# Will this change to a Trainium2 kernel pass its check?

The kernel runs 3 model parts in a row (electra, cnx2, lstm) on the 8 cores of one Trainium2 chip. It is written with Tile and Bass and kept as a source tree under src/, which a build step joins into one file. The check builds it, runs it in the instruction-level simulator with the race detector on, and compares the outputs with a reference. The source before the change passes.

## The change

~~~diff
--- a/src/cnx2/output.py
+++ b/src/cnx2/output.py
@@ -1,10 +1,12 @@
+from src.common.order import after
 from src.common.types import BF16, P
 from src.cnx2.config import CT, D, T
 TILES = T // P
 def rows(k, i):
-    x, y, ps = k.sb("l_xT"), k.sb(f"c_y{i % 2}"), k.ps(6 + i % 2, [P, D], BF16, "y1")
+    x, y, ps = k.sb("l_xT"), k.sb(f"c_y{i}"), k.ps(6 + i % 2, [P, D], BF16, "y1")
     for t in range(CT):
         k.nc.tensor.transpose(ps[:, t * P : (t + 1) * P], x[:, t, i * P : (i + 1) * P], k.sb("ident")[:, :])
     k.nc.scalar.copy(y[:], ps[:])
-    k.nc.sync.dma_start(out=k.outs[1][i * P : (i + 1) * P, :], in_=y[:])
+def store(k, i, gate):
+    after(k, k.nc.sync.dma_start(out=k.outs[1][i * P : (i + 1) * P, :], in_=k.sb(f"c_y{i}")[:]), gate, "between exchanges")
 
--- a/src/cnx2/plan.py
+++ b/src/cnx2/plan.py
@@ -35,7 +35,7 @@
 SPANS = [
     Span("c_mask", (P, WIDE), F32, "begin", "c0_sum"),
     Span("c_yT", (P, CT, OWN), BF16, "c1_sum", "l_recur"),
-    *[Span(f"c_y{i}", (P, D), BF16, "l_recur", "l_recur") for i in range(2)],
+    *[Span(f"c_y{i}", (P, D), BF16, "l_recur", "l_recur") for i in range(T // P)],
     *block_spans(0),
     *block_spans(1),
 ]
--- a/src/electra/attention.py
+++ b/src/electra/attention.py
@@ -49,7 +49,8 @@
         if i + 1 < NT:
             normalize(k, i + 1)
         if i:
-            spin(k, 6 + i % 2, 1)
+            if i + 1 < NT:
+                spin(k, 6 + i % 2, 1)
             mix(k, i - 1)
     windows(k)
 
--- a/src/electra/qkv.py
+++ b/src/electra/qkv.py
@@ -16,7 +16,7 @@
         c = slice(h * HALF, (h + 1) * HALF)
         pairs = [(w[:, t, :], xT[:, t, c]) for t in range(KT)] + [(row[:, : 2 * E], ones[:1, :HALF])]
         group(k, qk[:, h, :HALF], pairs)
-        spin(k, 7, 2)
+        spin(k, 7, 4)
         nc.vector.tensor_single_scalar(k.sb("e_qT")[:, c], qk[:E, h, :HALF], SCALE, ALU.mult)
         nc.scalar.activation(k.sb("e_kT")[:, c], qk[E:, h, :HALF], ACT.Copy)
 def values(k):
--- a/src/lstm/plan.py
+++ b/src/lstm/plan.py
@@ -6,7 +6,7 @@
 from src.lstm.config import B, CH, CT, CU, FM, FS, GATES, H, HS, HT, IN, KR, KT, PARTS, POS, Q, ROWS, STEPS, T, ZW
 COLS = Columns("l", dict(b_mup=FM, g_m=HT, b_m=HT), "c0_conv", "l_begin", "l_out")
 RAW = (("e_ffn", "c0_conv"), ("c0_up", "c0_down"), ("c1_conv", "c1_conv"), ("c1_up", "c1_down"))
-SETS = 2
+SETS = 3
 def part_spans(c):
     l = f"l{c}_"
     return [
@@ -29,10 +29,10 @@
     *[Span(f"l_wback{r}_raw", (P, GATES, HS), BF16, *RAW[2 + r // 6]) for r in range(KR)],
     *[Span(f"l_win{t}", (P, CH, GATES, CU), BF16, RAW[t // 6][1], "l_recur") for t in range(KT)],
     *[Span(f"l_wback{r}", (P, CH, GATES, CU), BF16, RAW[2 + r // 6][1], "l_recur") for r in range(KR)],
-    Span("l_bin_raw", (1, GATES, HS), BF16, "c1_down", "l_begin"),
+    Span("l_bin_raw", (1, GATES, HS), BF16, "c0_conv", "l_begin"),
     Span("l_bin", (1, CH, GATES, CU), BF16, "l_begin", "l_recur"),
-    Span("l_h0", (B, H), BF16, "c1_down", "l_begin"),
-    Span("l_c0", (P, HS), BF16, "c1_down", "l_begin"),
+    Span("l_h0", (B, H), BF16, "c0_conv", "l_begin"),
+    Span("l_c0", (P, HS), BF16, "c0_conv", "l_begin"),
     Span("l_off", (P, 1), F32, "c0_conv", "c1_up"),
     Span("l_iota", (P, CT, HS), F32, "c0_up", "c1_up"),
     Span("l_sel", (P, CT, HS), BF16, "c1_up", "l_out"),
@@ -44,8 +44,8 @@
     *[Span(f"l_t{i}", (P, 3, CU), F32, "l_begin", "l_recur") for i in range(2)],
     *[Span(f"l_hb{i}", (P, CU), BF16, "l_begin", "l_recur") for i in range(2)],
     *[Span(f"l_hs{i}", (CU, P), BF16, "l_begin", "l_recur") for i in range(2)],
-    Span("l_wo", (P, KR, HS), BF16, "c1_down", "l_out"),
-    Span("l_brow", (1, HS + H), BF16, "c1_down", "l_out"),
+    Span("l_wo", (P, KR, HS), BF16, "c0_down", "l_out"),
+    Span("l_brow", (1, HS + H), BF16, "c0_conv", "l_out"),
     *[Span(f"l_wmup{t}", (P, 3, FS), BF16, "c0_conv", "l_out") for t in range(HT // 3)],
     *[Span(f"l_wmdown{m}", (P, H), BF16, "c0_down", "l_out") for m in range(FM)],
     Span("l_pick", (ROWS, Q), BF16, "begin", "l_out"),
--- a/src/lstm/recur.py
+++ b/src/lstm/recur.py
@@ -1,18 +1,21 @@
+from src.common.warm import spin
 from src.lstm.cell import update
 from src.lstm.config import B, CH, CU, STEPS
 from src.lstm.gates import Gates
+REST = 4
 AHEAD = 6
 def first_gates(k):
     got = k.sb("l_xg")
     gates = Gates(k, 0, lambda t: got[:, 0, t, :B])
     gates.state(stop=False)
     return gates
-def run(k, now, between):
+def run(k, now, arrived, between):
     h, x = k.sb("l_h"), k.sb("l_xT")
     for step in range(STEPS):
         slot = h[:, step + 1].rearrange("p (a j) b -> p a (j b)", j=CH)
         with k.exchange.open(slot, stream="state") as port:
             now.state() if step else now.inputs(stop=True)
+            arrived(step)
             then = None
             if step + 1 < STEPS:
                 rows = slice((step + 1) * B, (step + 2) * B)
@@ -23,4 +26,5 @@
                 then.inputs()
             now = then
         between(step)
+        spin(k, 7, REST)
 
--- a/src/lstm/tail.py
+++ b/src/lstm/tail.py
@@ -11,49 +11,50 @@
     def turn(self, c):
         with norm.open_turn(self.k, c) as port:
             norm.turn(self.k, c, port)
+    def arrived(self, step):
+        if 0 < step <= c_output.TILES:
+            c_output.store(self.k, step - 1, self.k.stream.gate())
     def between(self, step):
         k = self.k
         if step < c_output.TILES:
             c_output.rows(k, step)
-        if step == 3:
+        elif step == 3:
             self.open_proj(0)
         elif step == 4:
             self.close_proj(0)
         elif step == 5:
             norm.normalize(k, 0)
+            self.open_proj(1)
         elif step == 6:
             self.turn(0)
         elif step == 7:
             mlp.up(k, 0, (0, 1))
         elif step == 8:
             mlp.up(k, 0, (2,))
-            self.open_proj(1)
+            self.close_proj(1)
         elif step == 9:
-            self.close_proj(1)
-            mlp.partial(k, 0, (0,))
+            norm.normalize(k, 1)
+            mlp.partial(k, 0)
         elif step == 10:
-            norm.normalize(k, 1)
-            mlp.partial(k, 0, (1, 2))
             with mlp.open_down(k, 0) as port:
                 mlp.scatter(k, 0, port)
+            self.turn(1)
+            self.open_proj(2)
         elif step == 11:
-            self.open_proj(2)
-            norm.turned(k, 1)
+            mlp.up(k, 1)
     def rest(self):
         k = self.k
-        with norm.open_turn(k, 1) as port:
-            norm.gather(k, 1, port)
-        output.rows(k, 0)
         self.close_proj(2)
         with norm.open_turn(k, 2) as port:
-            mlp.up(k, 1)
+            mlp.partial(k, 1)
+            spin(k, 2, 3)
             norm.normalize(k, 2)
-            mlp.partial(k, 1, (0,))
             norm.turn(k, 2, port)
-        mlp.partial(k, 1, (1, 2))
         with mlp.open_down(k, 1) as port:
             mlp.scatter(k, 1, port)
-        opened, src = output.open_send(k, range(1), "out0", behind=plan.of(k, 2, "nTa")[:1, 0, 0, :1])
+        output.rows(k, 0)
+        output.rows(k, 1)
+        opened, src = output.open_send(k, range(2), "out0", behind=plan.of(k, 2, "nTa")[:1, 0, 0, :1])
         with opened as send:
             send([src])
         with mlp.open_down(k, 2) as port:
@@ -61,13 +62,12 @@
             mlp.partial(k, 2)
             mlp.scatter(k, 2, port)
         output.store(k, 0)
-        output.rows(k, 1)
+        output.store(k, 1)
         banks = output.open_rows(k, 2)
-        opened, src = output.open_send(k, range(1, 3), "out1")
+        opened, src = output.open_send(k, range(2, 3), "out1")
         with opened as send:
-            spin(k, 2, 6)
+            spin(k, 2, 8)
             output.close_rows(k, 2, banks)
             send([src])
-        output.store(k, 1)
         output.store(k, 2)
 
--- a/src/schedule.py
+++ b/src/schedule.py
@@ -50,16 +50,16 @@
     conv.take(k)
 LOADS = {
     "begin": (
-        lambda k, g: [l_plan.load_up(k, g, i) for i in range(4)],
-        lambda k, g: [l_plan.load_offset(k, g), l_plan.load_state(k, g, range(6))],
+        lambda k, g: [l_plan.load_offset(k, g), l_plan.load_small(k, g), *(l_plan.load_up(k, g, i) for i in range(4))],
+        lambda k, g: l_plan.load_state(k, g, range(6)),
     ),
     "up": (
         lambda k, g: l_plan.load_input(k, g, range(6, 12)),
         lambda k, g: l_plan.load_state(k, g, range(6, 12)),
     ),
     "down": (
-        lambda k, g: [l_plan.load_down(k, g, m) for m in range(3)],
-        lambda k, g: [l_plan.load_small(k, g), l_plan.load_proj(k, g)],
+        lambda k, g: [l_plan.load_proj(k, g), *(l_plan.load_down(k, g, m) for m in range(3))],
+        lambda k, g: None,
     ),
 }
 def block(k, b):
@@ -119,7 +119,7 @@
     spin(k, 6, 5)
     begin.take_input(k)
     tail = Tail(k)
-    recur.run(k, gates, tail.between)
+    recur.run(k, gates, tail.arrived, tail.between)
     k.stage("l_out")
     tail.rest()
 def run(k):
~~~

## Review

The diff changes SETS from 2 to 3 and moves the first stage of l_wo, l_brow, l_bin_raw, l_h0 and l_c0 in src/lstm/plan.py. From that hunk: which tiles depend on SETS, what stages do they live in, and how does the loader load_small gate its transfers?

~~~text
$ cat -n src/lstm/plan.py | sed -n '1,80p'
1	import concourse.bass as bass
2	import numpy as np
3	from src.common.arena import Span
4	from src.common.params import Columns
5	from src.common.types import BF16, CORES, F32, P
6	from src.lstm.config import B, CH, CT, CU, FM, FS, GATES, H, HS, HT, IN, KR, KT, PARTS, POS, Q, ROWS, STEPS, T, ZW
7	COLS = Columns("l", dict(b_mup=FM, g_m=HT, b_m=HT), "c0_conv", "l_begin", "l_out")
8	RAW = (("e_ffn", "c0_conv"), ("c0_up", "c0_down"), ("c1_conv", "c1_conv"), ("c1_up", "c1_down"))
9	SETS = 2
10	def part_spans(c):
11	    l = f"l{c}_"
12	    return [
13	        Span(l + "z", (ROWS, ZW), F32, "l_recur", "l_out"),
14	        Span(l + "zr", (Q, CORES, ZW), F32, "l_recur", "l_out"),
15	        Span(l + "mv", (Q, 4), F32, "l_recur", "l_out"),
16	        Span(l + "n", (Q, H), BF16, "l_recur", "l_out"),
17	        Span(l + "nT", (P, HT, Q), BF16, "l_recur", "l_out"),
18	        Span(l + "nTa", (P, CORES, HT, Q), BF16, "l_recur", "l_out"),
19	        Span(l + "hid", (P, FM, ROWS), BF16, "l_recur", "l_out"),
20	        Span(l + "ys", (ROWS, H), BF16, "l_recur", "l_out"),
21	        Span(l + "yr", (ROWS, H), BF16, "l_recur", "l_out"),
22	    ]
23	def stream(c):
24	    return f"rows{c % SETS}"
25	def of(k, c, name):
26	    return k.sb(f"l{c % SETS}_{name}")
27	SPANS = [
28	    *[Span(f"l_win{t}_raw", (P, GATES, HS), BF16, *RAW[t // 6]) for t in range(KT)],
29	    *[Span(f"l_wback{r}_raw", (P, GATES, HS), BF16, *RAW[2 + r // 6]) for r in range(KR)],
30	    *[Span(f"l_win{t}", (P, CH, GATES, CU), BF16, RAW[t // 6][1], "l_recur") for t in range(KT)],
31	    *[Span(f"l_wback{r}", (P, CH, GATES, CU), BF16, RAW[2 + r // 6][1], "l_recur") for r in range(KR)],
32	    Span("l_bin_raw", (1, GATES, HS), BF16, "c1_down", "l_begin"),
33	    Span("l_bin", (1, CH, GATES, CU), BF16, "l_begin", "l_recur"),
34	    Span("l_h0", (B, H), BF16, "c1_down", "l_begin"),
35	    Span("l_c0", (P, HS), BF16, "c1_down", "l_begin"),
36	    Span("l_off", (P, 1), F32, "c0_conv", "c1_up"),
37	    Span("l_iota", (P, CT, HS), F32, "c0_up", "c1_up"),
38	    Span("l_sel", (P, CT, HS), BF16, "c1_up", "l_out"),
39	    Span("l_c", (P, CU), F32, "l_begin", "l_recur"),
40	    Span("l_xg", (P, CORES, CT, POS), BF16, "c1_down", "l_recur"),
41	    Span("l_xT", (P, CT, T), BF16, "l_begin", "l_out"),
42	    Span("l_h", (P, STEPS + 1, KR, B), BF16, "c1_sum", "l_out"),
43	    *[Span(f"l_s{i}", (P, GATES, CU), F32, "l_begin", "l_recur") for i in range(2)],
44	    *[Span(f"l_t{i}", (P, 3, CU), F32, "l_begin", "l_recur") for i in range(2)],
45	    *[Span(f"l_hb{i}", (P, CU), BF16, "l_begin", "l_recur") for i in range(2)],
46	    *[Span(f"l_hs{i}", (CU, P), BF16, "l_begin", "l_recur") for i in range(2)],
47	    Span("l_wo", (P, KR, HS), BF16, "c1_down", "l_out"),
48	    Span("l_brow", (1, HS + H), BF16, "c1_down", "l_out"),
49	    *[Span(f"l_wmup{t}", (P, 3, FS), BF16, "c0_conv", "l_out") for t in range(HT // 3)],
50	    *[Span(f"l_wmdown{m}", (P, H), BF16, "c0_down", "l_out") for m in range(FM)],
51	    Span("l_pick", (ROWS, Q), BF16, "begin", "l_out"),
52	    Span("l_y", (ROWS, PARTS, H), BF16, "begin", "l_out"),
53	    *COLS.spans,
54	    *[s for c in range(SETS) for s in part_spans(c)],
55	]
56	def specs(all8):
57	    return {
58	        "lstm_w_o": (None, all8),
59	        "lstm_b_o": (all8,),
60	        "lstm_w_mup": (None, all8),
61	        "lstm_b_mup": (all8,),
62	        "lstm_w_mdown": (all8, None),
63	    }
64	def load_input(k, gate, tiles):
65	    w = k.ins["lstm_w_in"][:, :].rearrange("(t p) (g n) -> p t g n", p=P, g=GATES)
66	    for t in tiles:
67	        win = k.sb(f"l_win{t}_raw")
68	        k.stream.load(win, [(win[:], w[:, t, :, bass.ds(k.pid * HS, HS)])], gate=gate)
69	def load_state(k, gate, tiles):
70	    w = k.ins["lstm_w_back"][:, :].rearrange("(p r) (g n) -> p r g n", p=P, g=GATES)
71	    for r in tiles:
72	        wback = k.sb(f"l_wback{r}_raw")
73	        k.stream.load(wback, [(wback[:], w[:, r, :, bass.ds(k.pid * HS, HS)])], gate=gate)
74	def load_small(k, gate):
75	    i, ld, mine = k.ins, k.stream.load, bass.ds(k.pid * HS, HS)
76	    b, h0, c0, row = (k.sb("l_" + x) for x in ("bin_raw", "h0", "c0", "brow"))
77	    ld(b, [(b[:], i["lstm_b_in"][:].rearrange("(o g n) -> o g n", o=1, g=GATES)[:, :, mine])], gate=gate)
78	    ld(h0, [(h0[:], i["lstm_h0"][:, :])], gate=gate)
79	    ld(c0, [(c0[B * j : B * (j + 1), :], i["lstm_c0"][:, mine]) for j in range(4)], gate=gate)
80	    vec = lambda name: i[name][:].rearrange("(o n) -> o n", o=1)
~~~

Part tiles l{c}_* and the stream name rows{c} both take c modulo SETS (lines 23 to 26), and every loader uses k.stream.load with the given gate. The names of stream() and of() lead on: where is each stream name declared, and where are banks, gates and named exchanges taken in src/?

~~~text
$ grep -rnE 'rows[0-9{]|SETS|stream\(|stream=|\.gate\(|def after|after\(|open_turn|open_down|open_send|open_proj|close_proj|"out[01]"|\.ps\(|ps\(' src
src/electra/proj.py:9:        self.k, self.ps = k, [k.ps(b, [P, HALF], F32, name) for b in banks]
src/electra/output.py:6:    ps = k.ps(6, [P, D], BF16, "y0")
src/electra/attention.py:10:    s, q = k.ps(2 * (i % 2), [P, 2, BANK_F32], F32, "s"), k.sb("e_qT")[:, i * P : (i + 1) * P]
src/electra/attention.py:20:    t = k.ps(4 + i % 2, [P, NT, P], BF16, "pT")
src/electra/attention.py:25:    o, pT = k.ps(6 + i % 2, [E, P], F32, "o"), k.sb(f"e_pT{i % 2}")
src/electra/ffn.py:19:    y, h = Sums(k, (6, 7), "y"), [k.ps(2 + i, [P, NR], F32, "h") for i in range(BANKS)]
src/electra/qkv.py:9:        ps, x = k.ps(t % 4, [P, KT, P], F32, "xT"), k.sb(f"e_x{t}")
src/electra/qkv.py:14:    qk = k.ps(4, [P, 2, BANK_F32], F32, "qk")
src/electra/qkv.py:23:    xT, row, ones, v = k.sb("e_xT"), k.sb("e_brow"), k.sb("ones"), k.ps(7, [P, NT, E], F32, "v")
src/cnx2/down.py:9:    loads(k.stream.gate(behind=hid[:, 0, :1]))
src/cnx2/down.py:10:    banks = [k.ps(t, [P, T], F32, "down") for t in range(CT)]
src/cnx2/grn.py:10:    tot = k.ps(5, [P, CORES], F32, "sizes")
src/cnx2/output.py:5:    x, y, ps = k.sb("l_xT"), k.sb(f"c_y{i % 2}"), k.ps(6 + i % 2, [P, D], BF16, "y1")
src/cnx2/total.py:6:    ps = k.ps(6, [P, CT, cols], F32, "total")
src/cnx2/conv.py:25:    diag, banks = k.sb(f"c{b}_diag"), [k.ps(h, [P, HALF], F32, "conv") for h in range(2)]
src/cnx2/up.py:10:    loads(k.stream.gate(behind=h[:, 0, 0, :1]))
src/cnx2/up.py:11:    banks, total = [k.ps(3 + m, [P, T], F32, "up") for m in range(FM)], k.ps(6, [P, 1], F32, "size")
src/cnx2/up.py:27:        rest = k.ps(7, [P, BANK_F32], F32, "spin")
src/schedule.py:41:    gate = k.stream.gate()
src/schedule.py:69:        loads["begin"](k.stream.gate())
src/common/params.py:20:        ps = k.ps(bank, [P, self.rows], BF16, f"{self.name}_t")
src/common/transpose.py:3:    ps, ident = k.ps(bank, [P, len(which), rows], BF16, name), k.sb("ident")
src/common/warm.py:7:    turn_over(k, k.ps(bank, [P, BANK_F32], F32, "spin"), count)
src/common/section.py:27:    def after(self, inst, flag, count):
src/common/stream.py:11:        ps = self.k.ps(7, [1, 1], F32, "probe")
src/common/stream.py:21:            after(self.k, section, gate, "loads run between exchanges")
src/common/order.py:3:def after(k, late, early, reason):
src/common/exchange.py:14:        inc = self.c.remote_dma_broadcast_einops(self.dst, src, remote_sem=self.c.sems[0], **word)
src/common/exchange.py:20:    def open(self, dst, stream=None):
src/common/exchange.py:21:        with self.k.tc.collective(replica_groups=GROUP, shared_outs=[dst], sems=1, stream=stream) as c:
src/common/exchange.py:24:    def open_rank0(self, slots, stream="out", behind=None):
src/common/exchange.py:28:        with tc.collective(replica_groups=GROUP, shared_outs=wholes, sems=1, stream=stream) as c:
src/common/kernel.py:20:    def ps(self, first, shape, dtype, name):
src/lstm/gates.py:6:        self.ps = k.ps(step % 2, [P, GATES, CU], F32, "gates")
src/lstm/recur.py:14:        with k.exchange.open(slot, stream="state") as port:
src/lstm/proj.py:7:        self.ps = k.ps(3, [P, HS], F32, "z")
src/lstm/proj.py:25:    with k.exchange.open(of(k, c, "zr")[:], stream=stream(c)) as port:
src/lstm/norm.py:16:def open_turn(k, c):
src/lstm/norm.py:17:    return k.exchange.open(of(k, c, "nTa")[:], stream=stream(c))
src/lstm/output.py:9:        ps = k.ps((4, 5, 6, 7)[n], [P, NW], F32, "last")
(74 lines in all)
~~~

The grep shows src/lstm/proj.py:25 and src/lstm/norm.py:17 open exchanges with stream(c) and src/lstm/proj.py:7 takes bank 3; it printed no declaration of stream names. From k.exchange in the diff: how does src/common/exchange.py implement the exchange?

~~~text
$ grep -rnE . src/common/exchange.py
1:from contextlib import contextmanager
2:from concourse import mybir
3:from concourse.replica_groups import get_cc_xor_peer_info
4:from src.common.types import CORES, GROUP
5:ARMS = 256
6:class Port:
7:    def __init__(self, c, dst):
8:        self.c, self.dst = c, dst
9:    def gather(self, src, pattern, **sizes):
10:        self._send(src, repeat=pattern, sizes=sizes or None)
11:    def scatter(self, src, pattern, **sizes):
12:        self._send(src, rearrange=pattern, sizes=sizes or None)
13:    def _send(self, src, **word):
14:        inc = self.c.remote_dma_broadcast_einops(self.dst, src, remote_sem=self.c.sems[0], **word)
15:        self.c.wait_inc(self.c.sems[0], inc, acquire=[self.dst])
16:class Exchange:
17:    def __init__(self, k):
18:        self.k = k
19:    @contextmanager
20:    def open(self, dst, stream=None):
21:        with self.k.tc.collective(replica_groups=GROUP, shared_outs=[dst], sems=1, stream=stream) as c:
22:            yield Port(c, dst)
23:    @contextmanager
24:    def open_rank0(self, slots, stream="out", behind=None):
25:        wholes, tc = [whole for whole, _ in slots], self.k.tc
26:        if behind is not None:
27:            self.k.nc.gpsimd.tensor_copy(self.k.sb("scrap")[:1, :1], behind)
28:        with tc.collective(replica_groups=GROUP, shared_outs=wholes, sems=1, stream=stream) as c:
29:            def send(sources):
30:                for arm in tc.SwitchCoreId([mybir.EngineType.Pool], n=ARMS):
31:                    rank = arm.logical % CORES
32:                    if rank:
33:                        to = peer(arm, rank)
34:                        for (_, slot), src in zip(slots, sources):
35:                            c.remote_dma(
36:                                slot(rank), src, remote_sem=c.sems[0],
37:                                pid=to.peer_pid, routing_id=to.peer_routing_id, dma_engine_mask=to.peer_dma_mask,
38:                            )
39:                    else:
40:                        c.wait_entry_barrier(synchronizes=wholes)
(45 lines in all)
~~~

From src/lstm/proj.py:7 and :25 in the printed list: the file takes bank 3; open_proj(0) stays at step 3, open_proj(1) moves from step 8 to 5 and open_proj(2) from 11 to 10. Which banks, destination tiles and waits does the projection file use, and how is a projection closed?

~~~text
$ cat -n src/lstm/proj.py | sed -n '1,50p'
1	from src.common.types import BF16, F32, P
2	from src.lstm.config import B, CT, HS, KR, PART, Q, ZP
3	from src.lstm.plan import of, stream
4	class Sums:
5	    def __init__(self, k, c):
6	        self.k, self.c = k, c
7	        self.ps = k.ps(3, [P, HS], F32, "z")
8	    def term(self, lhsT, rhs, start=False, stop=False):
9	        for t in range(PART):
10	            out = self.ps[B * t : B * (t + 1), :]
11	            self.k.nc.tensor.matmul(out, lhsT(self.c * PART + t), rhs, start=start, stop=stop, tile_position=(0, B * t))
12	    def inputs(self):
13	        k, x = self.k, self.k.sb("l_xT")
14	        self.term(lambda t: k.sb("ones")[:1, :B], k.sb("l_brow")[:, :HS], start=True)
15	        for i in range(CT):
16	            self.term(lambda t: x[:, i, t * B : (t + 1) * B], k.sb("l_sel")[:, i, :])
17	    def states(self):
18	        h, w = self.k.sb("l_h"), self.k.sb("l_wo")
19	        for r in range(KR):
20	            self.term(lambda t: h[:, t + 1, r, :], w[:, r, :], stop=r == KR - 1)
21	def send(k, c, ps):
22	    z = of(k, c, "z")
23	    k.nc.vector.bn_stats(z[:, ZP:], ps[:])
24	    k.nc.scalar.copy(z[:, :ZP].bitcast(BF16), ps[:])
25	    with k.exchange.open(of(k, c, "zr")[:], stream=stream(c)) as port:
26	        port.scatter(z[:], "R (S q) n -> S q R n", q=Q)
27	def open_part(k, c):
28	    sums = Sums(k, c)
29	    sums.inputs()
30	    return sums
31	def close_part(k, c, sums):
32	    sums.states()
33	    send(k, c, sums.ps)
~~~

From output.open_send and output.rows in the diff, and the bank list printed at src/lstm/output.py:9: the send ranges change from range(1) and range(1, 3) to range(2) and range(2, 3). Which tiles and shapes do these functions use for a given range?

~~~text
$ cat -n src/lstm/output.py | sed -n '1,70p'
1	from src.common.clear import clear as clear_slots
2	from src.common.matmul import copy, group
3	from src.common.types import BF16, F32, P
4	from src.lstm.config import HS, NN, NW, Q, ROWS, ZP
5	from src.lstm.plan import of
6	def open_rows(k, c):
7	    zr, banks = of(k, c, "zr"), []
8	    for n in range(NN):
9	        ps = k.ps((4, 5, 6, 7)[n], [P, NW], F32, "last")
10	        bias = k.sb("l_brow")[:, HS + n * NW : HS + (n + 1) * NW]
11	        group(k, ps[:Q, :], [(k.sb("ones")[:1, :Q], bias)], stop=False)
12	        z = zr[:, 2 * n : 2 * n + 2, :ZP].bitcast(BF16)
13	        group(k, ps[:Q, :].rearrange("p (r n) -> p r n", n=HS), [(k.sb("ident")[:Q, :Q], z)], start=False, stop=False)
14	        banks.append(ps)
15	    return banks
16	def close_rows(k, c, banks):
17	    y, out = of(k, c, "yr"), k.sb("l_y")
18	    for n, ps in enumerate(banks):
19	        cols = slice(n * NW, (n + 1) * NW)
20	        group(k, ps[:Q, :], [(k.sb("l_pick")[:], y[:, cols])], start=False)
21	        copy(k, out[:Q, c, cols], ps[:Q, :], act=n % 2)
22	def rows(k, c):
23	    close_rows(k, c, open_rows(k, c))
24	def clear(k):
25	    clear_slots(k, k.sb("l_y")[:])
26	def open_send(k, parts, stream, behind=None):
27	    y = k.sb("l_y")[:, parts.start : parts.stop, :]
28	    return k.exchange.open_rank0([(y, lambda r: y[r * Q : (r + 1) * Q])], stream, behind), y[:Q]
29	def store(k, c):
30	    k.nc.sync.dma_start(out=k.outs[2][c * ROWS : (c + 1) * ROWS, :], in_=k.sb("l_y")[:, c, :])
~~~

The lines of src/common/exchange.py pass stream to tc.collective, and Sums holds bank 3 from open_part to close_part, now over steps 5 to 8 and from step 10. The mlp.up calls of the diff at steps 7, 8 and 11 lie in these spans; the mlp.partial and norm.normalize calls do not. Which banks and tiles do src/lstm/mlp.py and src/lstm/norm.py name?

~~~text
$ grep -rnE 'bank|[^a-z]of\(|range\(|^def|^[A-Z, ]+ =|transpose|spin|open|scatter|gather|import|group|copy' src/lstm
src/lstm/gates.py:1:from src.common.types import F32, P
src/lstm/gates.py:2:from src.lstm.config import B, CH, CT, CU, GATES, KR, KT
src/lstm/gates.py:8:        self.todo += [(x(t % CT), k.sb(f"l_win{t}")) for t in range(KT)]
src/lstm/gates.py:10:        for j in range(CH):
src/lstm/gates.py:21:        for r in range(KR):
src/lstm/recur.py:1:from src.lstm.cell import update
src/lstm/recur.py:2:from src.lstm.config import B, CH, CU, STEPS
src/lstm/recur.py:3:from src.lstm.gates import Gates
src/lstm/recur.py:4:AHEAD = 6
src/lstm/recur.py:5:def first_gates(k):
src/lstm/recur.py:10:def run(k, now, between):
src/lstm/recur.py:12:    for step in range(STEPS):
src/lstm/recur.py:13:        slot = h[:, step + 1].rearrange("p (a j) b -> p a (j b)", j=CH)
src/lstm/recur.py:14:        with k.exchange.open(slot, stream="state") as port:
src/lstm/recur.py:21:            port.gather(hs[:], "R (p a) c -> S (R p) a c", a=CU // 16)
src/lstm/proj.py:1:from src.common.types import BF16, F32, P
src/lstm/proj.py:2:from src.lstm.config import B, CT, HS, KR, PART, Q, ZP
src/lstm/proj.py:3:from src.lstm.plan import of, stream
src/lstm/proj.py:9:        for t in range(PART):
src/lstm/proj.py:15:        for i in range(CT):
src/lstm/proj.py:19:        for r in range(KR):
src/lstm/proj.py:21:def send(k, c, ps):
src/lstm/proj.py:22:    z = of(k, c, "z")
src/lstm/proj.py:24:    k.nc.scalar.copy(z[:, :ZP].bitcast(BF16), ps[:])
src/lstm/proj.py:25:    with k.exchange.open(of(k, c, "zr")[:], stream=stream(c)) as port:
src/lstm/proj.py:26:        port.scatter(z[:], "R (S q) n -> S q R n", q=Q)
src/lstm/proj.py:27:def open_part(k, c):
src/lstm/proj.py:31:def close_part(k, c, sums):
src/lstm/norm.py:1:from src.common import norms
src/lstm/norm.py:2:from src.common.types import BF16
src/lstm/norm.py:3:from src.lstm.config import EPS, HS, HT, Q, ZP
src/lstm/norm.py:4:from src.lstm.plan import COLS, of, stream
src/lstm/norm.py:5:def normalize(k, c):
src/lstm/norm.py:6:    zr, n, mv = of(k, c, "zr"), of(k, c, "n"), of(k, c, "mv")
src/lstm/norm.py:8:    norms.apply(k, n[:].rearrange("p (r n) -> p r n", n=HS), zr[:, :, :ZP].bitcast(BF16), Q, mv)
src/lstm/norm.py:9:def turned(k, c):
src/lstm/norm.py:10:    norms.turned(k, (5, 6), of(k, c, "n"), HT - 2, Q, COLS.cols(k, "g_m"), COLS.cols(k, "b_m"), of(k, c, "nT"))
src/lstm/norm.py:11:def gather(k, c, port):
src/lstm/norm.py:12:    port.gather(of(k, c, "nT")[:], "R p t c -> S p R t c")
src/lstm/norm.py:13:def turn(k, c, port):
(206 lines in all)
~~~

That list shows norm.turned on banks 5 and 6 and no mlp line, being cut at 40; mlp's banks stay open. The diff also moves loads in src/schedule.py and starts l_h0, l_c0, l_bin_raw, l_brow at c0_conv and l_wo at c0_down. At which stage of which block does each loader run?

~~~text
$ cat -n src/schedule.py | sed -n '28,107p'
28	    qkv.project(k)
29	    k.stage("e_attn")
30	    with k.exchange.open(k.sb("e_mixT")[:]) as port:
31	        attention.attend(k)
32	        port.scatter(k.sb("e_mix")[:], "R (p a) S c -> S (R p) a c", a=4)
33	    k.nc.scalar.preload_act_table(ACT.Gelu_apprx_tanh)
34	    k.stage("e_proj")
35	    e_plan.COLS.build(k, 6)
36	    ps = proj.open_sums(k)
37	    c_plan.COLS[0].build(k, 7)
38	    spin(k, 5, 12)
39	    proj.project(k, ps)
40	    k.stage("e_ffn")
41	    gate = k.stream.gate()
42	    for b in range(2):
43	        c_plan.load_weights(k, b, gate)
44	    l_plan.load_input(k, gate, range(6))
45	    y = ffn.ffn(k)
46	    taps.build(k, 0)
47	    taps.bias(k, 0)
48	    k.stage("e_out")
49	    ffn.finish(k, y)
50	    conv.take(k)
51	LOADS = {
52	    "begin": (
53	        lambda k, g: [l_plan.load_up(k, g, i) for i in range(4)],
54	        lambda k, g: [l_plan.load_offset(k, g), l_plan.load_state(k, g, range(6))],
55	    ),
56	    "up": (
57	        lambda k, g: l_plan.load_input(k, g, range(6, 12)),
58	        lambda k, g: l_plan.load_state(k, g, range(6, 12)),
59	    ),
60	    "down": (
61	        lambda k, g: [l_plan.load_down(k, g, m) for m in range(3)],
62	        lambda k, g: [l_plan.load_small(k, g), l_plan.load_proj(k, g)],
63	    ),
64	}
65	def block(k, b):
66	    ex, loads = k.exchange.open, {name: lambda g, f=f: f[b](k, g) for name, f in LOADS.items()}
67	    with ex(k.sb(f"c{b}_hTa")[:]) as port:
68	        k.stage(f"c{b}_conv")
69	        loads["begin"](k.stream.gate())
70	        if b == 0:
71	            down.prepare(k)
72	        conv.run(k, b, port)
73	    if b == 0:
74	        c_plan.COLS[1].build(k, 6)
75	        e_output.rows(k)
76	        conv.residual(k)
77	        taps.bias(k, 1)
78	        taps.build(k, 1, range(4))
79	    name = "l_wback" if b else "l_win"
80	    place.place_six(k, name, 0, 3 if b else 4)
81	    spin(k, 7, 11)
82	    with ex(k.sb(f"c{b}_sums")[:]) as port:
83	        k.stage(f"c{b}_up")
84	        up.run(k, b, port, loads["up"])
85	    if b:
86	        begin.select(k)
87	        e_output.store(k)
88	    else:
89	        begin.count(k)
90	    spin(k, 7, 5)
91	    with ex(k.sb(f"c{b}_yr")[:]) as port:
92	        k.stage(f"c{b}_down")
93	        grn.scale(k, b)
94	        down.run(k, b, port, loads["down"])
95	    if b == 0:
96	        taps.build(k, 1, range(4, 6))
97	    place.place_six(k, name, 6, 3 if b else 4)
98	    place.double(k, [f"{name}{t}" for t in range(12)])
99	    spin(k, 7, 13)
100	def cnx2(k):
101	    block(k, 0)
102	    k.stage("c0_sum")
103	    e_output.send(k, k.sb("c0_yr")[:1, 0, :1])
104	    total.first(k)
105	    block(k, 1)
106	    with k.exchange.open(k.sb("l_xg")[:]) as port:
107	        k.stage("c1_sum")
~~~

Lines 66 to 69 and 92 to 94 of src/schedule.py show load_small and load_offset issued in stage c0_conv and load_proj in c0_down, where the changed spans begin; early lifetime is met there. Still open: SBUF room, the gate and after. How does arena in src/common place tiles?

~~~text
$ grep -rnE . src/common/arena.py
1:from dataclasses import dataclass
2:import concourse.bass as bass
3:from src.common.stages import ORDER, STAGES
4:from src.common.types import BANK, size_of
5:ALIGN = 64
6:LIMIT = 207 * 1024
7:@dataclass(frozen=True)
8:class Span:
9:    name: str
10:    shape: tuple
11:    dtype: object
12:    born: str
13:    dies: str
14:    @property
15:    def bytes(self):
16:        n = size_of(self.dtype)
17:        for d in self.shape[1:]:
18:            n *= d
19:        return -(-n // ALIGN) * ALIGN
20:    def meets(self, other):
21:        return ORDER[self.born] <= ORDER[other.dies] and ORDER[other.born] <= ORDER[self.dies]
22:def place(spans):
23:    placed, at = [], {}
24:    for s in sorted(spans, key=lambda s: (-s.bytes, ORDER[s.born], s.name)):
25:        assert s.name not in at, s.name
26:        taken = sorted((at[t.name], at[t.name] + t.bytes) for t in placed if s.meets(t))
27:        off = 0
28:        for lo, hi in taken:
29:            if off + s.bytes <= lo:
30:                break
31:            off = max(off, hi)
32:        at[s.name] = off
33:        placed.append(s)
34:    return at
35:class Arena:
36:    def __init__(self, tc, stack, spans):
37:        self.spans = {s.name: s for s in spans}
38:        self.at = place(spans)
39:        self.top = max(self.at[s.name] + s.bytes for s in spans)
40:        assert self.top <= LIMIT, f"the plan needs {self.top} bytes of {LIMIT}"
(55 lines in all)
~~~

Lines 6 and 22 to 40 of src/common/arena.py place spans first fit and assert the top against 207 KiB; those lines do not give the top with SETS at 3. The gate in Tail.arrived stands inside the state exchange: what does src/common/stream.py put on which engine, and what does each gate wait for?

~~~text
$ grep -rnE . src/common/stream.py
1:from src.common.order import after
2:from src.common.types import F32
3:RING = 16
4:class Stream:
5:    def __init__(self, k):
6:        self.k, self.count = k, 0
7:        self.ring = [k.tc.alloc_semaphore(f"stream_{i}") for i in range(RING)]
8:    def gate(self, behind=None):
9:        if behind is None:
10:            return self.k.nc.tensor.nop()
11:        ps = self.k.ps(7, [1, 1], F32, "probe")
12:        return self.k.nc.tensor.matmul(ps[:, :], behind, behind, start=True, stop=True)
13:    def load(self, tile, pairs, queue="sp", gate=None):
14:        sem = self.ring[self.count % RING]
15:        self.count += 1
16:        engine = {"sp": self.k.nc.sync, "act": self.k.nc.scalar}[queue]
17:        with self.k.tc.tile_critical(name="load", done={(sem, 16 * len(pairs)): [tile[:]]}) as section:
18:            for out, in_ in pairs:
19:                engine.dma_start(out=out, in_=in_).then_inc(sem, 16)
20:        if gate:
21:            after(self.k, section, gate, "loads run between exchanges")
~~~

A gate without behind is only a tensor nop (lines 9 and 10), and loads rotate over 16 semaphores (line 14). Still open: Sums keeps bank 3 across mlp.up of parts 0 and 1. Which banks do mlp.up, mlp.partial and open_down take, and which tiles do they read?

~~~text
$ grep -rnE . src/lstm/mlp.py
1:from src.common.matmul import copy, group
2:from src.common.types import ACT, F32, P
3:from src.lstm.config import FM, H, HT, Q, ROWS
4:from src.lstm.plan import COLS, of, stream
5:def up(k, c, tiles=range(FM)):
6:    n, hid = of(k, c, "nTa"), of(k, c, "hid")
7:    for m in tiles:
8:        ps = k.ps(6 + m % 2, [P, ROWS], F32, "mup")
9:        group(k, ps[:], [(k.sb(f"l_wmup{t // 3}")[:, t % 3, m * P : (m + 1) * P], n[:, :, t, :]) for t in range(HT)])
10:        k.nc.scalar.activation(hid[:, m, :], ps[:], ACT.Relu, bias=COLS.col(k, "b_mup", m))
11:def partial(k, c, parts=range(H // 512)):
12:    hid, ys = of(k, c, "hid"), of(k, c, "ys")
13:    for n in parts:
14:        cols = slice(n * 512, (n + 1) * 512)
15:        ps = k.ps((7, 4, 5)[n], [P, 512], F32, "mdown")
16:        group(k, ps[:], [(hid[:, m, :], k.sb(f"l_wmdown{m}")[:, cols]) for m in range(FM)])
17:        copy(k, ys[:, cols], ps[:], act=n % 2)
18:def scatter(k, c, port):
19:    port.scatter(of(k, c, "ys")[:], "R (S q) n -> S (R q) n", q=Q)
20:def down(k, c, port):
21:    partial(k, c)
22:    scatter(k, c, port)
23:def open_down(k, c):
24:    return k.exchange.open(of(k, c, "yr")[:], stream=stream(c))
~~~

Lines 8, 15 and 24 of src/lstm/mlp.py show up on banks 6 and 7, partial on 7, 4 and 5, and open_down on stream(c); bank 3 is not among them. From tile_critical and collective(stream=...) printed above: how do the libraries treat a semaphore reused by a later load, and a further stream such as rows2?

~~~text
$ grep -rnE 'def collective|def tile_critical|stream: |[Ss]treams? (of|is|are|name|share|order)|per stream|same stream|done: |reuse.*sem|sem.*reuse|different streams' lib/concourse
(library or docs, not printed)
~~~

The grep pointed to tile_critical with its done argument at lib/concourse/tile_rust.pyi line 849; how tc.collective handles a stream stays unread. From the reordered loads on 16 semaphores in src/common/stream.py: what does done mean for the waits on a semaphore that a later load uses again?

~~~text
$ cat -n lib/concourse/tile_rust.pyi | sed -n '848,925p'
(library or docs, not printed)
~~~

The lines give only the signature of tile_critical; they do not show what done does on a reused semaphore, so this hazard stays open. Open as well are the SBUF top with a third set and the handling of stream rows2 in the library. Closed are bank 3, the part tiles and the load stages. Does the changed kernel pass?

## Verdict

1. The change gives part 2 its own tiles and stream (SETS 3), opens projections earlier, hoists loads, and sends output parts 0 and 1 together.
2. Part 2 now sends zr before output.rows(0) reads zr and yr of part 0. With two sets they would be the same tiles; src/lstm/plan.py:23-26 with SETS 3 separates them.
3. Sums holds bank 3 (proj.py:7) over mlp.up. mlp.up uses 6 and 7, partial 7, 4 and 5 (mlp.py:8, 15), turned 5 and 6, spin 7, gates 0 and 1: no cycle on bank 3.
4. states() reads h at t + 1 (proj.py:20). Part 1 closes after step 8, likely needing states up to 8; PART was not printed.
5. Loads of l_h0, l_c0, l_bin_raw and l_brow run in c0_conv and l_wo in c0_down (schedule.py:68-69, 92-94), where their spans now begin.
6. l_y columns 0:2 are sent, then stored; column 2 is sent apart (output.py:27-30).
7. c_y has a tile per row block; the store follows a tensor nop (stream.py:10), and between() fills the tile one step earlier.
8. Open: the reordered loads reuse 16 semaphores (stream.py:14), and tile_critical was seen only as a signature; before the change unconsumed loads likely shared them too. Open: the SBUF top against 207 KiB (arena.py:40), and stream rows2. These weigh most; all likely hold.

Forecast: passes.

## The check

~~~text
tile_stack_electra_cnx2_lstm.py: 46 modules, 1435 lines
Relative error of output 0 in the simulator: 4.383e-03
Relative error of output 1 in the simulator: 5.747e-03
Relative error of output 2 in the simulator: 6.816e-03
1 passed
~~~

## What the pass rests on

The check passed: the three outputs stay under 7e-03 relative error, and the hazards left open did not fire. Safety likely rests most on SETS = 3, since Tail.rest sends part 2's sums before output.rows(k, 0) reads part 0's zr. Does the kernel fail, and in what way, if parts 0 and 2 share one set again?

SETS = 3 in src/lstm/plan.py gives part 2 its own l2_zr. Tail.rest calls close_proj(2), whose send scatters into of(k, 2, "zr"), and later output.rows(k, 0), whose open_rows reads of(k, 0, "zr") as the residual. With SETS = 2 both names give l0_zr. Program order then makes the read follow the second arrival, so every access is ordered, but part 0 of output 2 is built from part 2's residual, and the comparison with the reference should fail.

~~~diff
--- a/src/lstm/plan.py
+++ b/src/lstm/plan.py
@@ -6,7 +6,7 @@
 from src.lstm.config import B, CH, CT, CU, FM, FS, GATES, H, HS, HT, IN, KR, KT, PARTS, POS, Q, ROWS, STEPS, T, ZW
 COLS = Columns("l", dict(b_mup=FM, g_m=HT, b_m=HT), "c0_conv", "l_begin", "l_out")
 RAW = (("e_ffn", "c0_conv"), ("c0_up", "c0_down"), ("c1_conv", "c1_conv"), ("c1_up", "c1_down"))
-SETS = 3
+SETS = 2
 def part_spans(c):
     l = f"l{c}_"
     return [
~~~

wrong values: the build and the race detector likely raise nothing, outputs 0 and 1 keep their errors, and output 2 exceeds its tolerance because its first 128 rows take part 2's residual.

~~~text
tile_stack_electra_cnx2_lstm.py: 46 modules, 1435 lines
Relative error of output 0 in the simulator: 4.383e-03
Relative error of output 1 in the simulator: 5.747e-03
Relative error of output 2 in the simulator: 6.429e-01
E   AssertionError: relative error 6.429079e-01 > 2e-2 in output 2
E   assert 0.6429079405090768 < 0.02
1 failed
~~~

## Why

In the changed Tail.rest of src/lstm/tail.py, close_proj(2) scatters part 2's sums into of(k, 2, "zr") before output.rows(k, 0) reads of(k, 0, "zr"). With SETS = 3 in src/lstm/plan.py these are l2_zr and l0_zr, and the check passed. With SETS = 2 alone restored both were l0_zr, and output 2 had relative error 6.429e-01, outputs 0 and 1 as before. That patch also merged the other tiles of parts 0 and 2 and their stream name, so the run does not isolate zr; no run isolates the reordered loads or the earlier projections.

Reading part 0's sums for output before sending part 2's held with a shared set, and reading them afterwards held with separate sets; the late read with a shared set gave wrong values.

Read before the verdict: src/lstm/plan.py:1-80, src/lstm/proj.py:1-50, src/lstm/output.py:1-70, src/schedule.py:28-107, lib/concourse/tile_rust.pyi:848-925.
